# Will this change to a Trainium2 kernel pass its check?

The kernel runs 3 model parts in a row (nemotron, olmoe, olmo) on the 8 cores of one Trainium2 chip. It is written with Tile and Bass and kept as a source tree under src/, which a build step joins into one file. The check builds it, runs it in the instruction-level simulator with the race detector on, and compares the outputs with a reference. The source before the change passes.

## The change

~~~diff
--- a/src/nemotron/oproj.py
+++ b/src/nemotron/oproj.py
@@ -17,8 +17,9 @@
     x2c = [L.small.tile([128, T], BF16, f"x2c{n}") for n in range(NO)]
     sq = L.small.tile([128, NO, T], BF16, "x2sq")
     sums = L.bank("sums")
+    completed = []
     for n, ps in enumerate(L.x2_ps):
-        last = plus(L, x2c[n][:], ps, L.c_bc[:])
+        completed.append(plus(L, x2c[n][:], ps, L.c_bc[:]))
         L.xchg.gather([(L.x2_all[n][:], x2c[n][:])])
     for n in range(NO):
         times(L, sq[:, n, :], x2c[n][:], x2c[n][:])
@@ -28,5 +29,5 @@
     L.nc.scalar.copy(out=hilo[:, 0, :], in_=sums[0:2, 0:T])
     L.nc.vector.tensor_tensor(out=hilo[:, 1, :], in0=sums[0:2, 0:T], in1=hilo[:, 0, :], op=ALU.subtract)
     L.xchg.stack(L.part[:], hilo[:])
-    return last
+    return completed[-2]
 
--- a/src/nemotron/stages.py
+++ b/src/nemotron/stages.py
@@ -56,13 +56,14 @@
         L.stream.load("late", late_vectors(L))
         attention(L, lambda h, mix: L.xchg.gather([(L.mix_all[h][:], mix[:])]))
 def project_and_share(L):
-    L.stream.load("second", up_proj(L, 0, 2, 4) + up_proj(L, 0, 4, 6), L.xchg.sends_to(L.mix_all[1]))
+    loads = up_proj(L, 0, 2, 4) + up_proj(L, 0, 4, 6) + up_proj(L, 0, 6, 7)
+    L.stream.load("second", loads, L.xchg.sends_to(L.mix_all[1]))
     gains2(L)
     project_out(L)
     clear_own(L)
     with L.block("x2"):
         last = send_x2(L)
-    cuts = [(0, 6, 8)] + [(n, r, r + 2) for n in (1, 2) for r in range(0, CORES, 2)]
+    cuts = [(0, 7, 8)] + [(n, r, r + 2) for n in (1, 2) for r in range(0, CORES, 2)]
     loads = [up_proj(L, *cut) for cut in cuts] + [down_proj(L, g) for g in range(3)]
     L.stream.load("third", sum(loads, []), [last])
 def widen(L):
~~~

## Review

The diff edits project_and_share in stages.py. What follows the third load in that file?

~~~text
$ cat -n src/nemotron/stages.py | sed -n '1,80p'
1	from src.common.hw import CORES, LN_EXP
2	from src.common.layer import Layer
3	from src.common.matmul import keep_warm
4	from src.common.rows import TO_OWNER
5	from src.nemotron.attention import attention
6	from src.nemotron.config import GROUP, KT, TB, XC
7	from src.nemotron.constants import (
8	    copy_own_columns, double_trig, make_constants, make_late_constants, make_selections, make_token_identity,
9	    ones_under,
10	)
11	from src.nemotron.ffn import Down, up
12	from src.nemotron.finish import (
13	    clear_own, own_columns, own_residual, own_selectors, own_stats, sum_taken,
14	)
15	from src.nemotron.loads import down_proj, inputs, k_q_v, late_vectors, out_proj, up_proj, vectors
16	from src.nemotron.norms import (
17	    center_rows, gains2, norm1_stats, norm2_rows, norm2_stats, norm2_sums, rope_columns, scale2, stats, transposed,
18	)
19	from src.nemotron.oproj import project_out, send_x2
20	from src.nemotron.plan import PLAN
21	from src.nemotron.qkv import project_k
22	def open_layer(program):
23	    return Layer(program, "nemotron", 0, PLAN)
24	def start(L):
25	    constants = L.program.constants
26	    constants.make_first()
27	    L.stream.load("x", inputs(L))
28	    first, angles = vectors(L)
29	    L.stream.load_small("vectors", first, lane="side_first")
30	    L.stream.load_small("angles", angles)
31	    L.nc.scalar.preload_act_table_set(LN_EXP)
32	    L.program.read_core_index()
33	    ones_under(L, 0, L.nc.vector)
34	    constants.make_identity()
35	    make_token_identity(L)
36	    ones_under(L, 1, L.nc.gpsimd)
37	    make_constants(L)
38	    constants.make_float()
39	    keep_warm(L, 23)
40	    center_rows(L)
41	    keep_warm(L, 2)
42	    L.wu = {}
43	    L.stream.load("first", k_q_v(L) + out_proj(L) + up_proj(L, 0, 0, 2))
44	def attend(L):
45	    transposed(L)
46	    double_trig(L)
47	    project_k(L, 0, XC)
48	    stats(L)
49	    rope_columns(L)
50	    project_k(L, XC, KT)
51	    make_late_constants(L)
52	    copy_own_columns(L)
53	    norm1_stats(L)
54	    make_selections(L)
55	    with L.block("mix", counted=False):
56	        L.stream.load("late", late_vectors(L))
57	        attention(L, lambda h, mix: L.xchg.gather([(L.mix_all[h][:], mix[:])]))
58	def project_and_share(L):
59	    L.stream.load("second", up_proj(L, 0, 2, 4) + up_proj(L, 0, 4, 6), L.xchg.sends_to(L.mix_all[1]))
60	    gains2(L)
61	    project_out(L)
62	    clear_own(L)
63	    with L.block("x2"):
64	        last = send_x2(L)
65	    cuts = [(0, 6, 8)] + [(n, r, r + 2) for n in (1, 2) for r in range(0, CORES, 2)]
66	    loads = [up_proj(L, *cut) for cut in cuts] + [down_proj(L, g) for g in range(3)]
67	    L.stream.load("third", sum(loads, []), [last])
68	def widen(L):
69	    keep_warm(L, 12, "warm_up")
70	    scale2(L, 0)
71	    up(L, {
72	        4: lambda: scale2(L, 1), 6: lambda: own_columns(L, 0), 8: lambda: own_columns(L, 1),
73	        11: lambda: norm2_sums(L), 12: lambda: norm2_stats(L), 13: lambda: scale2(L, 2), 14: lambda: own_columns(L, 2),
74	        15: lambda: own_stats(L), 17: lambda: norm2_rows(L), 18: lambda: own_selectors(L),
75	    })
76	def narrow(L, x, meanwhile):
77	    down = L.down = Down(L)
78	    for g in range(2):
79	        down.block_a(g)
80	        cols = slice(GROUP * g, GROUP * (g + 1))
~~~

The diff edits send_x2 in oproj.py. What does the returned instruction stand for, and what else does the function do?

~~~text
$ cat -n src/nemotron/oproj.py | sed -n '1,40p'
1	from src.common.evacuate import plus, times
2	from src.common.hw import ALU, BF16, CORES
3	from src.common.matmul import accumulate, keep_warm, side_by_side
4	from src.nemotron.config import HEADS, NO, T, TH
5	def project_out(L):
6	    L.x2_ps = [ps[:, 0:T] for ps in L.banks("x2_ps")]
7	    for n, ps in enumerate(L.x2_ps):
8	        cols = slice(n * 128, (n + 1) * 128)
9	        side_by_side(
10	            L, [(ps[:, a * TH : (a + 1) * TH], L.x_own[:, a, cols], L.ident[:, 0:TH]) for a in range(2)], stop=False
11	        )
12	    keep_warm(L, 9)
13	    for h, n in ((0, 0), (0, 1), (0, 2), (1, 0), (2, 0), (1, 1), (2, 1), (1, 2), (2, 2)):
14	        terms = [(L.wo[h][:, r, n * 128 : (n + 1) * 128], L.mix_all[h][:, r, :]) for r in range(CORES)]
15	        accumulate(L, L.x2_ps[n], terms, start=False, stop=h == HEADS - 1, check=False, arrived=L.mix_all[h])
16	def send_x2(L):
17	    x2c = [L.small.tile([128, T], BF16, f"x2c{n}") for n in range(NO)]
18	    sq = L.small.tile([128, NO, T], BF16, "x2sq")
19	    sums = L.bank("sums")
20	    for n, ps in enumerate(L.x2_ps):
21	        last = plus(L, x2c[n][:], ps, L.c_bc[:])
22	        L.xchg.gather([(L.x2_all[n][:], x2c[n][:])])
23	    for n in range(NO):
24	        times(L, sq[:, n, :], x2c[n][:], x2c[n][:])
25	        terms = [(L.unit_cols[:, i, :], src) for i, src in enumerate((x2c[n][:], sq[:, n, :]))]
26	        accumulate(L, sums[:, 0:T], terms, start=n == 0, stop=n == NO - 1, check=False)
27	    hilo = L.small.tile([2, 2, T], BF16, "hilo")
28	    L.nc.scalar.copy(out=hilo[:, 0, :], in_=sums[0:2, 0:T])
29	    L.nc.vector.tensor_tensor(out=hilo[:, 1, :], in0=sums[0:2, 0:T], in1=hilo[:, 0, :], op=ALU.subtract)
30	    L.xchg.stack(L.part[:], hilo[:])
31	    return last
~~~

oproj.py showed the return value is the completion of plus on the last x2c chunk, lines 21 and 31; the change returns the one before. stages.py 59 to 67 shows two load groups. What does up_proj allocate, and how does it name its tiles?

~~~text
$ cat -n src/nemotron/loads.py | sed -n '1,62p'
1	from src.common.hw import BF16, CORES, F32
2	from src.common.stream import Load
3	from src.nemotron.config import D, DOWN_CUTS, FF, HEADS, KT, ROT, T, TH, TQ, XB, XC
4	def in_blocks(w):
5	    return w.rearrange("(b p c) f -> p b c f", b=XB, p=128)
6	def inputs(L):
7	    L.x = L.placed_all([TH + 1, 2, D // XB], BF16, "x", XB)
8	    x = L.ins["x"].rearrange("(a p) (b f) -> b p a f", p=TH, b=XB)
9	    return [Load(L.x[b], x[b], out=L.x[b][0:TH], piece=None) for b in range(XB)]
10	def vectors(L):
11	    ins = L.ins
12	    L.wd = [
13	        [L.w_down.tile([128, hi - lo, 1024], BF16, f"wd{g}{lo}") for lo, hi in zip(cuts, cuts[1:])]
14	        for g, cuts in enumerate(DOWN_CUTS)
15	    ]
16	    L.b_row = L.wd[2][0][:].rearrange("b i f -> b (i f)")[:, 0 : D // XB]
17	    L.trig = L.wd[2][1][0 : 2 * TQ, 0, 0 : T // TQ * ROT].rearrange("p (s f) -> p s f", f=ROT)
18	    L.trig2 = L.wd[2][1][0 : 2 * TQ, 1, 0 : T // TQ * ROT * 2].rearrange("p (s k f) -> p s k f", k=2, f=ROT)
19	    L.junk = L.wd[1][2][0:TH, 0, :]
20	    L.nc.vector.memset(L.b_row.bitcast(F32), 0.0)
21	    L.g1 = L.small.tile([128, KT], BF16, "g1")
22	    g1 = L.g1[:].rearrange("p (b c) -> p b c", b=XB)
23	    return [
24	        Load(L.g1, ins["g_a"][:].rearrange("(b p c) -> p b c", b=XB, p=128), out=g1),
25	        Load(L.wd[2][0], ins["b_a"][:].rearrange("(b f) -> b f", b=XB), out=L.b_row[0:XB]),
26	    ], [
27	        Load(L.wd[2][1], ins[name].rearrange("(q s) f -> q s f", q=TQ), out=L.trig[i * TQ : (i + 1) * TQ])
28	        for i, name in enumerate(("cos", "sin"))
29	    ]
30	def late_vectors(L):
31	    L.gb2_rows = L.small.tile([KT, 2, 128], BF16, "gb2_rows")
32	    return [
33	        Load(L.gb2_rows, L.ins[name][:].rearrange("(k p) -> k p", p=128), out=L.gb2_rows[:, i, :])
34	        for i, name in enumerate(("g_m", "b_m"))
35	    ]
36	def k_q_v(L):
37	    L.wk = L.placed_all([128, XC, 128], BF16, "wk", XB)
38	    L.wq = L.placed_all([128, 4, 384], BF16, "wq", KT // 4)
39	    L.wv = L.placed_all([128, XC, 128], BF16, "wv", XB)
40	    wk, wq, wv = (in_blocks(L.ins[name]) for name in ("w_k", "w_q", "w_v"))
41	    cuts = [divmod(4 * k, XC) for k in range(KT // 4)]
42	    return (
43	        [Load(L.wk[b], wk[:, b]) for b in range(XB)]
44	        + [Load(L.wq[k], wq[:, b, c : c + 4]) for k, (b, c) in enumerate(cuts)]
45	        + [Load(L.wv[b], wv[:, b]) for b in range(XB)]
46	    )
47	def out_proj(L):
48	    L.wo = L.placed_all([128, CORES, 384], BF16, "wo", HEADS)
49	    wo = L.ins["w_o"].rearrange("(r h p) f -> h p r f", r=8, h=3)
50	    return [Load(L.wo[h], wo[h]) for h in range(HEADS)]
51	def up_proj(L, n, lo, hi):
52	    wu = L.ins["w_up"].rearrange("(r n p) f -> n p r f", r=8, n=3)
53	    tile = L.w_up.tile([128, hi - lo, FF // CORES], BF16, f"wu{n}_{lo}")
54	    for r in range(lo, hi):
55	        L.wu[n, r] = tile[:, r - lo]
56	    return [Load(tile, wu[n][:, lo:hi])]
57	def down_proj(L, g):
58	    wd = L.ins["w_down"].rearrange("(i p) f -> p i f", p=128)
59	    cuts = DOWN_CUTS[g]
60	    return [
61	        Load(L.wd[g][k], wd[:, lo:hi, g * 1024 : (g + 1) * 1024]) for k, (lo, hi) in enumerate(zip(cuts, cuts[1:]))
62	    ]
~~~

The oproj.py and stages.py lines did not show how a load uses its after list. In stream.py, which queue, which semaphore and which waits does a load group get?

~~~text
$ cat -n src/common/stream.py | sed -n '1,45p'
1	from collections import namedtuple
2	from src.common.order import wait_for
3	LANES = 10
4	SHORT = 2304
5	Load = namedtuple("Load", "tile src out piece", defaults=(None, SHORT))
6	def by_partition(w, rows):
7	    return w.rearrange("(p k) c -> p k c", k=rows)
8	class Stream:
9	    def __init__(self, tc):
10	        self.tc, self.nc = tc, tc.nc
11	        self.lanes = [tc.alloc_semaphore(f"lane{k}") for k in range(LANES)]
12	        self.side = {}
13	        self.issued = 0
14	        self.last = {}
15	    def load(self, name, loads, after=()):
16	        done, count = {}, {}
17	        with self.tc.tile_critical(name=f"load_{name}", done=done) as section:
18	            for one in loads:
19	                k = self.issued % LANES
20	                self.issued += 1
21	                before = count.get(k, 0)
22	                if k in self.last:
23	                    self.nc.sync.wait_ge(self.lanes[k], before)
24	                self._start(self.nc.sync, one, self.lanes[k])
25	                count[k] = before + 16
26	                done[self.lanes[k], count[k]] = [one.tile]
27	                self.last[k] = one.tile
28	        for one in after:
29	            wait_for(self.tc, section, one)
30	    def load_small(self, name, loads, lane="side"):
31	        if lane not in self.side:
32	            self.side[lane] = self.tc.alloc_semaphore(lane)
33	        sem = self.side[lane]
34	        done = {(sem, 16 * len(loads)): [one.tile for one in loads]}
35	        with self.tc.tile_critical(name=f"side_{name}", done=done):
36	            self.nc.scalar.wait_ge(sem, 0)
37	            for one in loads:
38	                self._start(self.nc.scalar, one, sem)
39	    def load_now(self, out, src):
40	        self.nc.scalar.dma_start(out=out, in_=src)
41	    @staticmethod
42	    def _start(engine, one, sem):
43	        kw = {} if one.piece is None else {"max_dma_last_dim": one.piece}
44	        out = one.tile[:] if one.out is None else one.out
45	        engine.dma_start(out=out, in_=one.src, **kw).then_inc(sem, 16)
~~~

stages.py line 20 imports plan.py of nemotron, likely the memory plan. Where do the tiles of the up projection lie?

~~~text
$ cat -n src/nemotron/plan.py | sed -n '1,45p'
1	from src.common.arena import PAGES, Plan, SBUF_BYTES, STRIP_A
2	from src.common.exchange import Shared
3	from src.common.hw import BF16, CORES, KIB
4	from src.nemotron.config import GROUP, HEADS, NO, T, TA
5	WORK = PAGES[12]
6	SMALL = PAGES[19]
7	_WORK = {
8	    "x0": 0, "x1": 6144, "u": 12288, "wk0": 22272, "wk1": 25344, "wv0": 28416, "wv1": 31488,
9	    "wq": 34560, "wo": 52992,
10	    "mix_all0": 0, "mix_all1": 3072, "mix_all2": 6144,
11	    "x2_all0": 12288, "x2_all1": 15360, "x2_all2": 18432, "part": 21504, "h2": 22272,
12	    "rows2": 36864, "x2_own": 40320, "relu0": 50304, "relu1": 51072, "relu2": 51840,
13	    "part_a": 52992, "part_a2": 57088, "part_b": 59136, "parts_a": 62208, "parts_a2": 40704, "parts_b": 42752,
14	    "resid": 0, "rows_a": 6144, "sel_b": 20992, "y_a": 26368, "y_b": 28416,
15	}
16	_WORK |= {f"hid{f}": 46848 + 384 * f for f in range(9)}
17	_WORK |= {f"wq{k}": _WORK["wq"] + 3072 * k for k in range(6)}
18	_WORK |= {f"wo{h}": _WORK["wo"] + 6144 * h for h in range(3)}
19	BANKS = {
20	    "b_a": (7,), "c_row": (6,), "xt": range(6), "tabs": (3,), "rstd": (3,), "rep1": (0,),
21	    "kk": (7,), "z": (5, 6, 4), "zv": (2,), "kr": (2,), "vp": (3,),
22	    "gr_k": (1,), "gr_q": (7,), "gr_v": (3,), "gr_up": (3,),
23	    "s": (1, 0, 7), "pt": (1, 0, 7), "o": (5, 6, 3),
24	    "cb": (4,), "gb2": (3,), "x2_ps": (3, 4, 6), "sums": (5,), "tot": (7,), "c_own": (3,),
25	    "rep2": (4,),
26	    "up": (0, 1, 2, 5, 6),
27	    "down_a0": (3, 4), "down_a1": (7, 0), "down_a2": (3, 4), "down_b": (1, 3, 7),
28	    "resid": (2, 5, 6), "rows_a": (2, 5, 6, 0), "rows_rest": (3, 4),
29	    "warm": (7,), "warm_x": (6,), "warm_heads": (2,), "warm_up": (6,),
30	}
31	PLAN = Plan(
32	    places={name: WORK + at for name, at in _WORK.items()} | {"rows_rest": STRIP_A},
33	    areas={
34	        "w_down": (PAGES[0], 54 * KIB),
35	        "w_up": (PAGES[6], 54 * KIB),
36	        "small": (SMALL, SBUF_BYTES - SMALL),
37	    },
38	    banks=BANKS,
39	    warm="warm",
40	    blocks={
41	        "mix": (HEADS, {"mix_all": Shared([128, CORES, T], BF16, HEADS)}),
42	        "x2": (NO + 1, {"x2_all": Shared([128, CORES, T], BF16, NO), "part": Shared([2 * CORES, 2, T], BF16)}),
43	        "sum": (4, {"parts_a": Shared([TA, 2 * GROUP], BF16)}),
44	    },
45	)
~~~

plan.py line 1 imports from arena.py, likely the placing of memory. How is a tile given its offset?

~~~text
$ cat -n src/common/arena.py | sed -n '1,69p'
1	from collections import namedtuple
2	from concourse import mybir
3	from src.common.hw import KIB
4	SBUF_BYTES = 212864
5	PAGE = 8 * KIB
6	FIXED = 0
7	STRIP_A, STRIP_B, STRIP_C, STRIP_D = 52224, 107520, 121856, 209664
8	PAGES = [
9	    start + PAGE * n
10	    for start, count in ((3 * KIB, 6), (58368, 6), (113664, 1), (135936, 9))
11	    for n in range(count)
12	]
13	_ENDS = sorted([FIXED, STRIP_A, STRIP_B, STRIP_C, STRIP_D, *PAGES]) + [SBUF_BYTES]
14	assert all(hi - lo == PAGE for lo, hi in zip(_ENDS, _ENDS[1:]) if lo in PAGES)
15	BANK = 2 * KIB
16	BANKS = 8
17	Plan = namedtuple("Plan", "places areas banks warm blocks")
18	def bytes_of(shape, dtype):
19	    free = mybir.dt.size(dtype)
20	    for n in shape[1:]:
21	        free *= n
22	    return -(-free // 32) * 32
23	class Arena:
24	    def __init__(self, tc, stack):
25	        self.sbuf = stack.enter_context(tc.tile_pool(name="arena", bufs=1))
26	        self.psum = stack.enter_context(tc.psum_pool(name="banks", bufs=1))
27	        self.spans = {}
28	        self.pinned = {}
29	    def tile(self, shape, dtype, name, at):
30	        end = at + bytes_of(shape, dtype)
31	        assert 0 <= at and end <= SBUF_BYTES, f"{name}: bytes {at} .. {end} are outside the arena"
32	        for other, (lo, hi) in self.pinned.items():
33	            assert end <= lo or hi <= at, f"{name} lies on {other}, which other cores may still write"
34	        tile = self.sbuf.tile(shape, dtype, name=name, offset=at)
35	        self.spans[tile[:].tensor.name] = (at, end)
36	        return tile
37	    def bank(self, k, shape, dtype, name):
38	        assert 0 <= k < BANKS and bytes_of(shape, dtype) <= BANK, f"{name} does not fit in bank {k}"
39	        return self.psum.tile(shape, dtype, name=name, offset=BANK * k)
40	    def pin(self, tiles):
41	        for tile in tiles:
42	            name = tile[:].tensor.name
43	            self.pinned[name] = self.spans[name]
44	    def unpin(self, tiles):
45	        for tile in tiles:
46	            del self.pinned[tile[:].tensor.name]
47	class Area:
48	    def __init__(self, arena, start, size):
49	        self.arena, self.next, self.end = arena, start, start + size
50	    def tile(self, shape, dtype, name):
51	        at, self.next = self.next, self.next + bytes_of(shape, dtype)
52	        assert self.next <= self.end, f"{name}: the area is {self.next - self.end} bytes too small"
53	        return self.arena.tile(shape, dtype, name, at)
54	class Slots:
55	    def __init__(self, arena, places):
56	        self.arena, self.places, self.turn = arena, places, 0
57	    def tile(self, shape, dtype, name):
58	        at = self.places[self.turn % len(self.places)]
59	        self.turn += 1
60	        return self.arena.tile(shape, dtype, name, at)
61	class BankRings:
62	    def __init__(self, arena, rings):
63	        self.arena, self.rings = arena, rings
64	        self.turn = dict.fromkeys(rings, 0)
65	    def tile(self, shape, dtype, name, ring):
66	        banks = self.rings[ring]
67	        k = banks[self.turn[ring] % len(banks)]
68	        self.turn[ring] += 1
69	        return self.arena.bank(k, shape, dtype, name)
~~~

The reads showed the lanes wait relative to their section, stream.py 23, and wu tiles are taken in sequence from a 54 KiB area. In order.py, does wait_for add a true dependency or a hint?

~~~text
$ cat -n src/common/order.py | sed -n '1,15p'
1	from concourse import mybir
2	def wait_for(tc, inst, one, reason="the DMA engines are reserved for the exchange"):
3	    tc.add_manual_dep(
4	        inst, one.ins.name,
5	        mybir.DependencyInfo(mybir.DependencyClass.Sync, mybir.DependencyReason.DATA),
6	        reason=reason,
7	    )
8	def drop_waits(tc, inst, others, reason):
9	    for other in others:
10	        tc.declare_no_dep(inst.ins, other.ins, reason=reason)
11	    return inst
12	def settle(engine, tiles):
13	    engine.clobber_nop([engine.lower_ap(t[:]) for t in tiles])
14	def landed(engine, tiles):
15	    engine.keepalive_nop([engine.lower_ap(t[:]) for t in tiles])
~~~

order.py made wait_for a sync dependency. loads.py line 53 sizes a wu tile by FF // CORES and line 14 uses DOWN_CUTS. In config.py, what are FF and the number of down loads?

~~~text
$ cat -n src/nemotron/config.py | sed -n '1,32p'
1	from src.common.hw import CORES, EIGHT_WAY
2	T = 192
3	D = 3072
4	ROT = 32
5	HEADS = 3
6	FF = 9216
7	KT = D // 128
8	NO = 3
9	FF_T = FF // CORES // 128
10	GROUP = 1024
11	GROUPS = D // GROUP
12	HALF = GROUP // 2
13	EPS = 1e-5
14	TH = 96
15	TP = T + 128 - TH
16	TA, TB = 128, T - 128
17	RA, RB = TA // CORES, TB // CORES
18	C_COLS = 128
19	XB = 2
20	XC = KT // XB
21	TQ = 24
22	DOWN_CUTS = ((0, 3, 6, 9), (0, 3, 6, 9), (0, 3, 6, 8, 9))
23	def input_shard_spec():
24	    cols = (None, EIGHT_WAY)
25	    return {
26	        "w_q": cols,
27	        "w_k": cols,
28	        "w_v": cols,
29	        "w_o": cols,
30	        "w_up": cols,
31	        "w_down": (EIGHT_WAY, None),
32	    }
~~~

config.py gives FF 9216. oproj.py depends on plus from evacuate.py. Does plus return a single instruction, and on which engine does it run?

~~~text
$ cat -n src/common/evacuate.py | sed -n '1,18p'
1	from src.common.hw import ACT, ALU
2	from src.common.spread import over_last
3	def copier(L, turn):
4	    return L.nc.scalar.copy if turn % 2 else L.nc.vector.tensor_copy
5	def engine_of(L, turn):
6	    return L.nc.scalar if turn % 2 else L.nc.vector
7	def copy_out(L, turn, out, in_):
8	    return copier(L, turn)(out=out, in_=in_)
9	def times_columns(L, out, in_, factors):
10	    return L.nc.vector.tensor_tensor(out=out, in0=in_, in1=over_last(factors, out.shape[2]), op=ALU.mult)
11	def times_rows(L, out, in_, factor, on_act=False):
12	    if on_act:
13	        return L.nc.scalar.activation(out=out, in_=in_, func=ACT.Copy, scale=factor)
14	    return L.nc.vector.tensor_scalar(out=out, in0=in_, scalar1=factor, scalar2=None, op0=ALU.mult)
15	def times(L, out, in0, in1):
16	    return L.nc.vector.tensor_tensor(out=out, in0=in0, in1=in1, op=ALU.mult)
17	def plus(L, out, in0, in1):
18	    return L.nc.vector.tensor_tensor(out=out, in0=in0, in1=in1, op=ALU.add)
~~~

Open hazards: lane numbers shifted by one load, and the earlier start of the third group. stream.py line 17 opens tile_critical with a done map. Where in the docs is tile_critical with done described?

~~~text
$ grep -rnE 'tile_critical|done=|max_dma_last_dim' docs
(library or docs, not printed)
~~~

The docs grep pointed to 02-tile.md lines 118 to 160 for critical sections with done. What is the kernel's own duty when two sections share a lane, and when does a section enter?

~~~text
$ cat -n docs/trainium-docs/programming-models/02-tile.md | sed -n '114,172p'
(library or docs, not printed)
~~~

For a section with done=, 02-tile.md 147 counts the listed values from the section's entry, and 02-tile.md 153 has Tile hold a body instruction back until prior work on what it accesses is done. Does the changed kernel pass its check?

## Verdict

1. The change moves the load of wu slice (0,6) into "second", gives (0,7) its own tile, and makes "third" wait for x2c1's plus instead of x2c2's (oproj.py 21, stages.py 59 to 67).
2. Memory: loads.py 53 takes tiles in sequence. A slice is 9216/8 x 2 = 2304 bytes, a multiple of 32, so slices 6 and 7 keep their bytes and the 24 slices still total 54 KiB. L.wu (0,7) maps to tile[:, 0]. Closed.
3. Overwrite of b_row, trig, trig2 and junk by "third": they are views of wd tiles (loads.py 16 to 19), and with done=, Tile holds each DMA of the body back until prior work on the tensors that this DMA accesses is done (02-tile.md 153). The plus wait is an extra, given in order.py 2 for the exchange. Closed.
4. Lanes: one more load shifts each later lane by one. stream.py 19 to 25 waits for the lane before reuse, ten loads back on the same queue; by 02-tile.md 157, a wait_ge of the body on a listed semaphore is raised by what that semaphore had counted when the section was entered. Thus no mixed counts and no cycle. Closed for this code; the later load lists were not opened and stay a small open risk.
5. Blocking: x2c1's plus precedes x2c2's on vector, so sync waits for less. Closed.
6. The heaviest risk, the lost later wait, comes out harmless: passes.

Forecast: passes.

## The check

~~~text
tile_stack_nemotron_olmoe_olmo.py: 51 modules, 2764 lines
Relative error of output 0 in the simulator: 6.282e-03
Relative error of output 1 in the simulator: 7.238e-03
Relative error of output 2 in the simulator: 8.804e-03
1 passed
~~~

## What the pass rests on

The result shows that the changed kernel passed, with relative errors of 6.282e-03, 7.238e-03 and 8.804e-03. The guard is the lane wait at stream.py 23 between loads of the third group. Does the race detector report a semaphore race once that wait is missing for the reused lanes of that group?

The third group has 19 loads on 10 lanes and, after the shift, starts at lane 1. The wait_ge at stream.py 23 keeps a second load on a lane from starting before the first has given its 16 increments. Without it, the load of wu (0,7) and the down load ten places later can be in flight on lane 1 together, so that a reader's wait for 16 can be met by mixed increments before the weights have landed. The kernel should then fail as a semaphore race, likely in the run and not in the build.

~~~diff
--- a/src/common/stream.py
+++ b/src/common/stream.py
@@ -19,7 +19,7 @@
                 k = self.issued % LANES
                 self.issued += 1
                 before = count.get(k, 0)
-                if k in self.last:
+                if k in self.last and (name != "third" or before == 0):
                     self.nc.sync.wait_ge(self.lanes[k], before)
                 self._start(self.nc.sync, one, self.lanes[k])
                 count[k] = before + 16
~~~

The build should pass and the simulator should stop with SemaphoreRace on a lane semaphore, likely lane1, between a matmul's wait for a wu tile and the increments of a later load of the third group.

~~~text
tile_stack_nemotron_olmoe_olmo.py: 51 modules, 2764 lines
E   concourse.bass_interp.WorkerRaceCondition: Worker process crashed during simulation: 1 (exit code 1), 2 (exit code 1), 3 (exit code 1), 4 (exit code 1), 5 (exit code 1), 6 (exit code 1), 7 (exit code 1), 8 (exit code 1)
E   Worker 1 raised bass_rust.SemaphoreRace: PE (I-6651) waits for semaphore $102 lane1 >= 48, which can be met by SP (I-1077) (incremented it to 48) and also by SP (I-1096) (incremented it to 64): on hardware the wait may pass after either.
E   (The other workers' errors are in this exception's `raised`, and on stderr.)
1 failed
~~~

## Why

The change loads wu slices (0,6) and (0,7) as two tiles, the first in "second", so the third group's first load moves from lane 0 to lane 1. Its 19 loads reuse nine of the ten lanes, and stream.py 23, which the change leaves alone, makes the sync queue wait for the earlier load on a lane before the later one starts. With that wait removed for lanes reused inside the group, worker 1 raised SemaphoreRace: PE's wait for lane1 >= 48 could be met by SP's increment to 48 or by its increment to 64. The runs do not isolate the earlier plus, completed[-2], from the tile split; both were present in each run shown.

Where two loads of the third group shared a lane, the kernel passed with the sync wait between them and raced without it.

Read before the verdict: src/nemotron/stages.py:1-80, src/nemotron/oproj.py:1-40, src/nemotron/loads.py:1-62, src/common/stream.py:1-45, src/nemotron/plan.py:1-45, src/common/arena.py:1-69, src/common/order.py:1-15, src/nemotron/config.py:1-32, src/common/evacuate.py:1-18, docs/trainium-docs/programming-models/02-tile.md:114-172.
